# Will this change to a Trainium2 kernel pass its check?

The kernel runs 3 model parts in a row (whispe, codegen350, persimmon) on the 8 cores of one Trainium2 chip. It is written with Tile and Bass and kept as a source tree under src/, which a build step joins into one file. The check builds it, runs it in the instruction-level simulator with the race detector on, and compares the outputs with a reference. The source before the change passes.

## The change

~~~diff
--- a/src/codegen350/plan.py
+++ b/src/codegen350/plan.py
@@ -7,8 +7,8 @@
     | {f"y1{j}": Place(A + 40 * KB + 2 * KB * j, (32, 1024), BF, "hand3", "end") for j in (0, 1)}
 )
 _SMALL = {
-    "a2_nm": Place(A + 44 * KB, (128, 4, 2), BF, "attn2", "attn2"),
-    "a2_rc": Place(A + 44 * KB + 32, (128, 4, 2), F32, "attn2", "attn2"),
+    "a2_nm": Place(A + 48 * KB, (128, 4, 2), BF, "attn2", "attn2"),
+    "a2_rc": Place(A + 48 * KB + 32, (128, 4, 2), F32, "attn2", "attn2"),
     "lm_st": Place(A + 44 * KB + 128, (32, 12), F32, "hand3", "hand3"),
     "lm_mv": Place(A + 44 * KB + 192, (32, 2), F32, "hand3", "hand3"),
     "lm_ve": Place(A + 44 * KB + 224, (32, 8), F32, "hand3", "hand3"),
--- a/src/common/consts.py
+++ b/src/common/consts.py
@@ -2,7 +2,7 @@
 from src.common.types import ALU, AX
 NEG = -(2.0 ** 100)
 LOADED = (16 * 5, 16 * 10, 16 * 5)
-BANK = (6, 4, 0)
+BANK = (6, 0, 0)
 SEMS = ("c_pool", "c_ld0", "c_ld1", "c_ld2", "c_cols", "c_vec", "c_sel")
 IDENT, FILLED, SHAPED = 2, 12, 19
 def _row(k, queue, dst, name, sem):
@@ -18,6 +18,8 @@
     _vectors(k, k.sp, 1)
     for dst, name in (("bo", "whispe_b_o"), ("bd1", "whispe_b_down"), ("bd2", "codegen350_b_down"), ("bd3", "persimmon_b_down")):
         _row(k, k.sp, k.t[dst][:], name, "c_ld1")
+def sp_third(k):
+    k.sp.wait_ge(k.s["a1_av"], 6)
     _vectors(k, k.sp, 2)
 def sp_angles(k):
     for name in ("cos", "sin"):
--- a/src/common/plan.py
+++ b/src/common/plan.py
@@ -1,4 +1,4 @@
-from src.common.arena import CONST, END, RING, B, Place
+from src.common.arena import CONST, END, RING, A, B, Place
 from src.common.types import BF, F32, KB
 _C = CONST
 PLACES = {
@@ -13,8 +13,8 @@
     "spread": Place(_C + 1952, (128, 2, 2, 16, 2), BF),
     "vb": Place(_C + 2208, (128, 8), BF),
     "vrow0": Place(B + 19 * KB, (1, 18 * 128), BF, "start", "norm1"),
-    "vrow1": Place(B + 32 * KB, (1, 40 * 128), BF, "start", "out1"),
-    "vrow2": Place(RING, (1, 40 * 128), BF, "start", "out1"),
+    "vrow1": Place(RING, (1, 40 * 128), BF, "start", "out1"),
+    "vrow2": Place(A + 38 * KB, (1, 40 * 128), BF, "out1", "hand2"),
     "vf": Place(_C + 2432, (128, 104), F32),
     "bv": Place(_C + 2880, (1, 128), BF),
     "hello": Place(_C + 3456, (128, 8, 16), BF),
--- a/src/schedule/first.py
+++ b/src/schedule/first.py
@@ -25,7 +25,10 @@
         stream.issue(k, loads, n)
     consts.sp_angles(k)
     o1.sp_own_rows(k)
-    for n in range(5, 15):
+    for n in range(5, 8):
+        stream.issue(k, loads, n)
+    consts.sp_third(k)
+    for n in range(8, 15):
         stream.issue(k, loads, n)
 def pool(k):
     consts.pool_ident(k)
@@ -34,15 +37,13 @@
     for m in range(6):
         n1.pool_rstd(k, m)
     consts.pool_shape(k)
-    for g in (0, 1):
-        o1.pool_deal(k, g)
-    for g in (0, 1):
-        own.pool_rstd(k, o1.NORM[g])
-        if g:
-            k.pool.wait_ge(k.s["r_e20b"], 16)
-            own.pool_gather(k, o1.NORM[1], "e21", "hall11")
-        else:
-            own.pool_gather_halves(k, o1.NORM[0], "e20", "hall10")
+    o1.pool_deal(k, 0)
+    own.pool_rstd(k, o1.NORM[0])
+    own.pool_gather_halves(k, o1.NORM[0], "e20", "hall10")
+    o1.pool_deal(k, 1)
+    own.pool_rstd(k, o1.NORM[1])
+    k.pool.wait_ge(k.s["r_e20b"], 16)
+    own.pool_gather(k, o1.NORM[1], "e21", "hall11")
     for q in range(4):
         mlp.pool_part(k, q, f"e3{q}", f"land1{q}")
     own.pool_rstd(k, HAND2)
@@ -71,20 +72,21 @@
     n1.lift(k, 5)
     consts.dve_sel(k)
     q1.dve_values(k, 1)
-    consts.dve_columns(k, 1)
-    a1.dve(k)
+    a1.dve_blocks(k)
     u0, u1 = o1.NORM
     own.dve_stats(k, u0)
     own.dve_moments(k, u0)
+    a1.dve_norm(k, 4)
     own.dve_scale(k, u0)
+    a1.dve_norm(k, 5)
     own.dve_lift(k, u0)
     o1.dve_low(k, 0)
+    consts.dve_columns(k, 1)
     own.dve_stats(k, u1)
     own.dve_moments(k, u1)
     own.dve_scale(k, u1)
     own.dve_lift(k, u1)
     o1.dve_low(k, 1)
-    consts.dve_columns(k, 2)
     for g in (0, 1):
         mlp.dve_gain(k, m1.FFN[g])
     for q in range(4):
@@ -95,6 +97,7 @@
     own.dve_stats(k, HAND2)
     own.dve_moments(k, HAND2)
     own.dve_scale(k, HAND2)
+    consts.dve_columns(k, 2)
     own.dve_lift(k, HAND2)
     for q in (4, 5):
         mlp.dve_part(k, q, m1.BANKS[q][1])
@@ -117,11 +120,13 @@
     q1.act_evacuate(k, 0)
     n1.lift(k, 4)
     q1.act_evacuate(k, 1)
-    a1.act(k)
+    a1.act_blocks(k)
     u0, u1 = o1.NORM
     own.act_keep(k, u0)
+    a1.act_lift(k, 4)
     own.act_scale(k, u0)
     own.act_lift(k, u0)
+    a1.act_lift(k, 5)
     own.act_keep(k, u1)
     own.act_scale(k, u1)
     own.act_lift(k, u1)
@@ -163,25 +168,23 @@
     n1.pe_turn(k, 5)
     q1.pe(k, 1)
     q1.pe_values(k, 1)
-    k.pe.wait_ge(k.s["q1_vv"], 1)
+    k.pe.wait_ge(k.s["q1_ev"], 8)
+    k.pe.wait_ge(k.s["q1_pad"], 5)
+    a1.pe_blocks(k)
+    a1.pe_logits(k)
+    k.pe.wait_ge(k.s["a1_mx"], 24)
+    o1.pe(k, 0)
+    a1.pe_mix(k, 4)
+    a1.pe_turn(k, 4)
+    a1.pe_mix(k, 5)
+    own.pe_turn(k, o1.NORM[0])
+    a1.pe_turn(k, 5)
+    k.pe.wait_ge(k.s["ln_lo"], 2)
     consts.pe_columns(k, 1)
-    a1.pe(k)
-    k.pe.wait_ge(k.s["a1_mx"], 24)
-    o1.pe_open(k, 0)
-    a1.pe_last(k, 4)
-    o1.pe_open(k, 1)
-    a1.pe_last(k, 5)
-    for i in (0, 1):
-        o1.pe_half(k, 0, i)
-    o1.pe_half(k, 1, 0)
-    own.pe_turn(k, o1.NORM[0])
-    o1.pe_half(k, 1, 1)
-    k.pe.wait_ge(k.s["ln_lo"], 2)
-    consts.pe_columns(k, 2)
+    o1.pe(k, 1)
     k.pe.wait_ge(k.s["a1_mn"], 6)
     k.pe.wait_ge(k.s["a1_lf"], 6)
     own.pe_turn(k, o1.NORM[1])
-    warm.pe(k, 8, 3)
     big, small = m1.FFN
     k.pe.wait_ge(k.s["ln_lo"], 4)
     k.pe.wait_ge(k.s["ln_ea"], 2)
@@ -192,7 +195,6 @@
             mlp.pe_up(k, big, tile, half)
     k.pe.wait_ge(k.s["w4"], 16)
     k.pe.wait_ge(k.s["ge"], 4)
-    k.pe.wait_ge(k.s["c_vec"], 4)
     for q in range(4):
         if q >= 2:
             k.pe.wait_ge(k.s["da"], q - 1)
@@ -211,8 +213,10 @@
         mlp.pe_up(k, small, tile)
     k.pe.wait_ge(k.s["da"], 4)
     k.pe.wait_ge(k.s["db"], 4)
+    consts.pe_columns(k, 2)
     own.pe_turn(k, HAND2)
     k.pe.wait_ge(k.s["ge"], 8)
+    k.pe.wait_ge(k.s["c_vec"], 4)
     mlp.pe_down(k, small, 0, m1.BANKS[4])
     warm.pe(k, 3, 4)
     k.pe.wait_ge(k.s["da"], 5)
--- a/src/whispe/attention.py
+++ b/src/whispe/attention.py
@@ -2,50 +2,59 @@
 from src.common import warm
 from src.whispe.config import Attn as C
 SEMS = sm.sems(C)
-def pe(k):
-    k.pe.wait_ge(k.s["q1_ev"], 8)
-    k.pe.wait_ge(k.s["q1_vv"], 2)
-    k.pe.wait_ge(k.s["q1_pad"], 5)
+def pe_blocks(k):
     sm.pe_scores(k, C, 0)
-    warm.pe(k, 8, 5)
+    warm.pe(k, 3, 5)
     sm.pe_scores(k, C, 1)
-    warm.pe(k, 5, 5)
-    k.pe.wait_ge(k.s["c_vec"], 3)
-    for b in (0, 1, 2):
+    warm.pe(k, 3, 5)
+    for b in (0, 1):
+        sm.pe_scores(k, C, 2 * b + 2)
         sm.pe_rows(k, C, b)
-        if b < 2:
-            sm.pe_scores(k, C, 2 * b + 2)
         for a in range(6):
             sm.pe_logits(k, C, b, a)
             if b and a == 1:
-                sm.pe_mix(k, C, 2 * b - 2)
-            if b < 2 and a == 2:
+                sm.pe_mix(k, C, 0)
+            if a == 2:
                 sm.pe_scores(k, C, 2 * b + 3)
             if b and a == 3:
-                sm.pe_turn(k, C, 2 * b - 2)
-                sm.pe_mix(k, C, 2 * b - 1)
-        if b:
-            sm.pe_turn(k, C, 2 * b - 1)
-def pe_last(k, n):
+                sm.pe_turn(k, C, 0)
+                sm.pe_mix(k, C, 1)
+    sm.pe_turn(k, C, 1)
+    for n in (2, 3):
+        sm.pe_mix(k, C, n)
+        if n == 2:
+            sm.pe_rows(k, C, 2)
+        sm.pe_turn(k, C, n)
+def pe_logits(k):
+    for a in range(6):
+        sm.pe_logits(k, C, 2, a)
+def pe_mix(k, n):
     sm.pe_mix(k, C, n)
+def pe_turn(k, n):
     sm.pe_turn(k, C, n)
-def dve(k):
+def dve_blocks(k):
     for n in (0, 1, 2, 3):
         sm.dve_max(k, C, n)
     for n in (0, 1):
         sm.dve_max(k, C, n + 4)
         sm.dve_norm(k, C, n)
-    for n in (2, 3, 4, 5):
+    for n in (2, 3):
         sm.dve_norm(k, C, n)
-def act(k):
-    for b in (0, 1, 2):
+def dve_norm(k, n):
+    sm.dve_norm(k, C, n)
+def act_blocks(k):
+    for b in (0, 1):
         sm.act_rows(k, C, b)
         for a in range(6):
             sm.act_exp(k, C, b, a)
             if b and a == 3:
-                sm.act_lift(k, C, 2 * b - 2)
-        if b:
-            sm.act_lift(k, C, 2 * b - 1)
-    for n in (4, 5):
-        sm.act_lift(k, C, n)
+                sm.act_lift(k, C, 0)
+    sm.act_lift(k, C, 1)
+    sm.act_lift(k, C, 2)
+    sm.act_rows(k, C, 2)
+    sm.act_lift(k, C, 3)
+    for a in range(6):
+        sm.act_exp(k, C, 2, a)
+def act_lift(k, n):
+    sm.act_lift(k, C, n)
 
~~~

## Review

The diff changes BANK, adds sp_third with a wait on a1_av, and moves consts.pe_columns and consts.dve_columns for groups 1 and 2. From the diff's src/common/consts.py: which semaphores and banks do the column loads, the PE turn and the DVE copy use, and what do they wait for?

~~~text
$ cat -n src/common/consts.py | sed -n '1,80p'
1	from src.common.plan import STEP, VECTORS
2	from src.common.types import ALU, AX
3	NEG = -(2.0 ** 100)
4	LOADED = (16 * 5, 16 * 10, 16 * 5)
5	BANK = (6, 4, 0)
6	SEMS = ("c_pool", "c_ld0", "c_ld1", "c_ld2", "c_cols", "c_vec", "c_sel")
7	IDENT, FILLED, SHAPED = 2, 12, 19
8	def _row(k, queue, dst, name, sem):
9	    queue.dma_start(dst, k.ins[name].rearrange("(o n) -> o n", o=1)).then_inc(k.s[sem], 16)
10	def _vectors(k, queue, step):
11	    for name, parts, cols, first in VECTORS[step]:
12	        at = first - STEP[step]
13	        _row(k, queue, k.t[f"vrow{step}"][:, 128 * at:128 * (at + parts * cols)], name, f"c_ld{step}")
14	def act_early(k):
15	    _vectors(k, k.act, 0)
16	    _row(k, k.act, k.t["bv"][:], "whispe_b_v", "c_ld0")
17	def sp_late(k):
18	    _vectors(k, k.sp, 1)
19	    for dst, name in (("bo", "whispe_b_o"), ("bd1", "whispe_b_down"), ("bd2", "codegen350_b_down"), ("bd3", "persimmon_b_down")):
20	        _row(k, k.sp, k.t[dst][:], name, "c_ld1")
21	    _vectors(k, k.sp, 2)
22	def sp_angles(k):
23	    for name in ("cos", "sin"):
24	        k.sp.dma_start(k.t[name][:], k.ins["codegen350_" + name].rearrange("(p m) d -> p m d", p=128)).then_inc(k.s["c_ld2"], 16)
25	def pe_columns(k, step):
26	    k.pe.wait_ge(k.s[f"c_ld{step}"], LOADED[step])
27	    for name, parts, cols, first in VECTORS[step]:
28	        for x in range(parts * cols):
29	            h, j, at = x // cols, x % cols, first - STEP[step]
30	            row = k.t[f"vrow{step}"][:, 128 * (at + h * cols):128 * (at + h * cols + cols)]
31	            mm = k.pe.matmul(k.bank[BANK[step]][:, at + x:at + x + 1], row[:, j::cols], k.t["ones"][0:1, 0:1], start=True, stop=True)
32	    mm.then_inc(k.s["c_cols"], 1)
33	def dve_columns(k, step):
34	    bank = k.bank[BANK[step]]
35	    k.dve.wait_ge(k.s["c_cols"], step + 1)
36	    k.dve.tensor_copy(k.t["vf"][:, STEP[step]:STEP[step + 1]], bank[:, 0:STEP[step + 1] - STEP[step]]).then_inc(k.s["c_vec"], 1)
37	    if step == 0:
38	        k.dve.tensor_copy(k.t["vb"][:], bank[:, 8:16]).then_inc(k.s["c_vec"], 1)
39	def pool_ident(k):
40	    s = k.s["c_pool"]
41	    k.pool.memset(k.t["ident"][:], 1.0).then_inc(s, 1)
42	    k.pool.wait_ge(s, 1)
43	    k.pool.affine_select(k.t["ident"][:], k.t["ident"][:], [[-1, 128]], ALU.is_equal, 0.0, base=0, channel_multiplier=1).then_inc(s, 1)
44	def pool_fill(k):
45	    t, s = k.t, k.s["c_pool"]
46	    for name, value in (("half", -0.5), ("ones", 1.0), ("sel", 0.0), ("seltmp", 1.0), ("mask", 0.0), ("maskT", 0.0), ("spread", 1.0)):
47	        k.pool.memset(t[name][:], value).then_inc(s, 1)
48	    k.pool.memset(t["swap"][:, :, 0], -1.0).then_inc(s, 1)
49	    k.pool.memset(t["swap"][:, :, 1], 1.0).then_inc(s, 1)
50	    k.pool.memset(t["cosT"][:], 1.0).then_inc(s, 1)
51	def pool_shape(k):
52	    t, s = k.t, k.s["c_pool"]
53	    k.pool.wait_ge(s, FILLED)
54	    k.pool.affine_select(t["seltmp"][:], t["seltmp"][:], [[1, 16], [16, 8]], ALU.is_equal, 0.0, base=0, channel_multiplier=-1).then_inc(s, 1)
55	    for name, sign in (("mask", 1), ("maskT", -1)):
56	        k.pool.affine_select(t[name][:], t[name][:], [[-sign, 128]], ALU.is_ge, NEG, base=0, channel_multiplier=sign).then_inc(s, 1)
57	    for e in (0, 1):
58	        k.pool.affine_select(t["swap"][:, :, e], t["swap"][:, :, e], [[-2, 64]], ALU.is_equal, 0.0, base=e - 1, channel_multiplier=1).then_inc(s, 1)
59	    k.pool.affine_select(t["spread"][:, :, 0], t["spread"][:, :, 0], [[0, 2], [-1, 16], [0, 2]], ALU.is_equal, 0.0, base=0, channel_multiplier=1).then_inc(s, 1)
60	    k.pool.affine_select(t["spread"][:, :, 1], t["spread"][:, :, 1], [[0, 2], [0, 16], [0, 2]], ALU.is_equal, 0.0, base=-16, channel_multiplier=1).then_inc(s, 1)
61	def dve_sel(k):
62	    k.dve.wait_ge(k.s["c_pool"], FILLED + 1)
63	    with k.nc.allow_low_precision("sums of one 1 and zeros"):
64	        k.dve.tensor_reduce(k.t["sel"][:, 80:96], k.t["seltmp"][:], AX.X, ALU.add).then_inc(k.s["c_sel"], 1)
~~~

Lines 25-38 show pe_columns waits on c_ld of its step and writes BANK[step] without waiting for earlier readers of that bank; dve_columns waits c_cols step+1. Open now: bank 0 reuse, vrow1 and vrow2 overlap, c_vec 3 and 4, engine orders. From the diff's fourth file: what does src/schedule/first.py place around the moved calls on SP, Pool and the first part of DVE?

~~~text
$ cat -n src/schedule/first.py | sed -n '1,80p'
1	from src.codegen350 import attention as a2
2	from src.codegen350 import finish as f2
3	from src.codegen350 import mlp as m2
4	from src.codegen350 import qkv as q2
5	from src.codegen350 import tables as tb
6	from src.common import consts, exchange, mlp, stream, warm
7	from src.common import ownnorm as own
8	from src.common import softmax as sm
9	from src.schedule.common import HAND2, end
10	from src.whispe import attention as a1
11	from src.whispe import finish as f1
12	from src.whispe import fold
13	from src.whispe import mlp as m1
14	from src.whispe import norm_in as n1
15	from src.whispe import outproj as o1
16	from src.whispe import qkv as q1
17	def sp(k, loads):
18	    for m in (0, 1, 2, 3):
19	        n1.sp_tokens(k, m)
20	    stream.issue(k, loads, 0)
21	    for m in (4, 5):
22	        n1.sp_tokens(k, m)
23	    consts.sp_late(k)
24	    for n in (1, 2, 3, 4):
25	        stream.issue(k, loads, n)
26	    consts.sp_angles(k)
27	    o1.sp_own_rows(k)
28	    for n in range(5, 15):
29	        stream.issue(k, loads, n)
30	def pool(k):
31	    consts.pool_ident(k)
32	    consts.pool_fill(k)
33	    exchange.hello(k)
34	    for m in range(6):
35	        n1.pool_rstd(k, m)
36	    consts.pool_shape(k)
37	    for g in (0, 1):
38	        o1.pool_deal(k, g)
39	    for g in (0, 1):
40	        own.pool_rstd(k, o1.NORM[g])
41	        if g:
42	            k.pool.wait_ge(k.s["r_e20b"], 16)
43	            own.pool_gather(k, o1.NORM[1], "e21", "hall11")
44	        else:
45	            own.pool_gather_halves(k, o1.NORM[0], "e20", "hall10")
46	    for q in range(4):
47	        mlp.pool_part(k, q, f"e3{q}", f"land1{q}")
48	    own.pool_rstd(k, HAND2)
49	    own.pool_gather_halves(k, HAND2, "e4", "hall2")
50	    k.pool.wait_ge(k.s["r_e4b"], 16)
51	    for q in (4, 5):
52	        mlp.pool_part(k, q, f"e3{q}", f"land1{q}")
53	    f1.pool_collect(k, 0)
54	    for q in (6, 7):
55	        mlp.pool_part(k, q, f"e5{m2.PIECES[q][0]}", f"land2{m2.PIECES[q][0]}")
56	def dve(k):
57	    q1.dve_pads(k)
58	    n1.dve_moments(k, 0)
59	    n1.dve_moments(k, 1)
60	    n1.dve_scale(k, 0)
61	    n1.dve_moments(k, 2)
62	    consts.dve_columns(k, 0)
63	    n1.dve_moments(k, 3)
64	    n1.lift(k, 1)
65	    fold.dve(k)
66	    n1.lift(k, 3)
67	    n1.dve_moments(k, 4)
68	    n1.dve_moments(k, 5)
69	    n1.dve_scale(k, 5)
70	    q1.dve_values(k, 0)
71	    n1.lift(k, 5)
72	    consts.dve_sel(k)
73	    q1.dve_values(k, 1)
74	    consts.dve_columns(k, 1)
75	    a1.dve(k)
76	    u0, u1 = o1.NORM
77	    own.dve_stats(k, u0)
78	    own.dve_moments(k, u0)
79	    own.dve_scale(k, u0)
80	    own.dve_lift(k, u0)
~~~

Lines 1-80 of first.py cover SP, Pool and the first part of DVE. From the diff's hunks of first.py: in which order do DVE and ACT run around the moved attention and column calls?

~~~text
$ cat -n src/schedule/first.py | sed -n '81,160p'
81	    o1.dve_low(k, 0)
82	    own.dve_stats(k, u1)
83	    own.dve_moments(k, u1)
84	    own.dve_scale(k, u1)
85	    own.dve_lift(k, u1)
86	    o1.dve_low(k, 1)
87	    consts.dve_columns(k, 2)
88	    for g in (0, 1):
89	        mlp.dve_gain(k, m1.FFN[g])
90	    for q in range(4):
91	        mlp.dve_part(k, q, m1.BANKS[q][1])
92	        if q == 2:
93	            tb.dve_tables(k)
94	    q2.dve_pads(k)
95	    own.dve_stats(k, HAND2)
96	    own.dve_moments(k, HAND2)
97	    own.dve_scale(k, HAND2)
98	    own.dve_lift(k, HAND2)
99	    for q in (4, 5):
100	        mlp.dve_part(k, q, m1.BANKS[q][1])
101	    mlp.dve_gain(k, m2.FFN)
102	    for n in (0, 1):
103	        q2.dve_products(k, n)
104	    q2.dve_values(k)
105	    a2.dve(k)
106	    for q in (6, 7):
107	        mlp.dve_part(k, q, m2.PIECES[q][1][1])
108	def act(k):
109	    consts.act_early(k)
110	    n1.act_scale(k, 1)
111	    n1.lift(k, 0)
112	    n1.act_scale(k, 2)
113	    n1.act_scale(k, 3)
114	    n1.lift(k, 2)
115	    fold.act(k)
116	    n1.act_scale(k, 4)
117	    q1.act_evacuate(k, 0)
118	    n1.lift(k, 4)
119	    q1.act_evacuate(k, 1)
120	    a1.act(k)
121	    u0, u1 = o1.NORM
122	    own.act_keep(k, u0)
123	    own.act_scale(k, u0)
124	    own.act_lift(k, u0)
125	    own.act_keep(k, u1)
126	    own.act_scale(k, u1)
127	    own.act_lift(k, u1)
128	    for tile in range(4):
129	        mlp.act_gelu(k, m1.FFN[0], tile)
130	    for q in range(4):
131	        mlp.act_part(k, q, m1.BANKS[q][0])
132	        if q < 2:
133	            tb.act_turned(k, q)
134	    for tile in (0, 1):
135	        mlp.act_gelu(k, m1.FFN[1], tile)
136	    own.act_keep(k, HAND2)
137	    own.act_scale(k, HAND2)
138	    own.act_lift(k, HAND2)
139	    for tile in (2, 3):
140	        mlp.act_gelu(k, m1.FFN[1], tile)
141	    for q in (4, 5):
142	        mlp.act_part(k, q, m1.BANKS[q][0])
143	    q2.act_values(k)
144	    for n in (0, 1):
145	        q2.act_turned(k, n)
146	    a2.act(k)
147	    for tile in range(4):
148	        mlp.act_gelu(k, m2.FFN, tile)
149	        sm.act_lift(k, a2.C, tile)
150	    for q in (6, 7):
151	        mlp.act_part(k, q, m2.PIECES[q][1][0])
152	def pe(k):
153	    k.pe.wait_ge(k.s["c_pool"], 12)
154	    n1.pe_turn(k, 0)
155	    consts.pe_columns(k, 0)
156	    for m in (1, 2, 3):
157	        n1.pe_turn(k, m)
158	    fold.pe(k)
159	    warm.pe(k, 2, 2)
160	    q1.pe(k, 0)
~~~

The orders of DVE and ACT are shown: tb.dve_tables stands at line 93, and the changed dve_columns(2) now comes after it. Hazards open: tables reading cos and sin, vf columns, bank 0, the vrow tiles, a1_av, a2_nm. From the diff's c_vec, c_ld2 and a1_av: who increments and who waits on them over src/?

~~~text
$ grep -rnE 'c_vec|c_ld|c_cols|a1_av|_av"|\["cos"\]|\["sin"\]|\["vf"\]|def vec|VECTORS =|STEP =|"whispe_[a-z_0-9]+", [0-9]|STEP\[' src
src/bringup/base.py:28:def vec(k, name, n, tag):
src/bringup/l1.py:6:    g, b = vec(k, "whispe_g_a", 1024, "l1g"), vec(k, "whispe_b_a", 1024, "l1b")
src/bringup/l1.py:33:    bv = row(k, "whispe_b_v", 128, "bv")
src/bringup/l1.py:48:    wo = weight(k, "whispe_w_o", 8, 1024, "wo", "(k p) n -> p k n")
src/bringup/l1.py:49:    bo = row(k, "whispe_b_o", 1024, "bo")
src/bringup/l1.py:61:    g, b = vec(k, "whispe_g_m", 1024, "l1gm"), vec(k, "whispe_b_m", 1024, "l1bm")
src/bringup/l1.py:70:    wu, bu = weight(k, "whispe_w_up", 8, 512, "wu"), vec(k, "whispe_b_up", 512, "bu")
src/bringup/l1.py:78:    wd, bd = weight(k, "whispe_w_down", 4, 1024, "wd"), row(k, "whispe_b_down", 1024, "bd")
src/common/mlp.py:18:    hall, vf = k.t[f.hall], k.t["vf"]
src/common/mlp.py:19:    k.dve.wait_ge(k.s["c_vec"], 3)
src/common/mlp.py:37:    k.act.wait_ge(k.s["c_vec"], 3)
src/common/mlp.py:43:    k.act.activation(dst, src, ACT.Gelu_apprx_tanh, bias=k.t["vf"][:, f.b_up + tile:f.b_up + tile + 1]).then_inc(k.s["ge"], 1)
src/common/consts.py:6:SEMS = ("c_pool", "c_ld0", "c_ld1", "c_ld2", "c_cols", "c_vec", "c_sel")
src/common/consts.py:12:        at = first - STEP[step]
src/common/consts.py:13:        _row(k, queue, k.t[f"vrow{step}"][:, 128 * at:128 * (at + parts * cols)], name, f"c_ld{step}")
src/common/consts.py:16:    _row(k, k.act, k.t["bv"][:], "whispe_b_v", "c_ld0")
src/common/consts.py:20:        _row(k, k.sp, k.t[dst][:], name, "c_ld1")
src/common/consts.py:24:        k.sp.dma_start(k.t[name][:], k.ins["codegen350_" + name].rearrange("(p m) d -> p m d", p=128)).then_inc(k.s["c_ld2"], 16)
src/common/consts.py:26:    k.pe.wait_ge(k.s[f"c_ld{step}"], LOADED[step])
src/common/consts.py:29:            h, j, at = x // cols, x % cols, first - STEP[step]
src/common/consts.py:32:    mm.then_inc(k.s["c_cols"], 1)
src/common/consts.py:35:    k.dve.wait_ge(k.s["c_cols"], step + 1)
src/common/consts.py:36:    k.dve.tensor_copy(k.t["vf"][:, STEP[step]:STEP[step + 1]], bank[:, 0:STEP[step + 1] - STEP[step]]).then_inc(k.s["c_vec"], 1)
src/common/consts.py:38:        k.dve.tensor_copy(k.t["vb"][:], bank[:, 8:16]).then_inc(k.s["c_vec"], 1)
src/common/plan.py:33:VECTORS = (
src/common/plan.py:34:    (("whispe_g_a", 1, 8, 0), ("whispe_b_a", 1, 8, 8), ("whispe_b_q", 1, 1, 16), ("whispe_b_k", 1, 1, 17)),
src/common/plan.py:35:    (("whispe_g_m", 1, 8, 18), ("whispe_b_m", 1, 8, 26), ("whispe_b_up", 1, 4, 34),
src/common/plan.py:39:STEP = (0, 18, 58, 98)
src/common/softmax.py:75:        k.act.wait_ge(k.s[c.p + "_av"], 2 * b - 2)
src/common/softmax.py:88:    mm.then_inc(k.s[c.p + "_av"], 1)
src/common/softmax.py:91:    k.dve.wait_ge(k.s[c.p + "_av"], n + 1)
src/whispe/fold.py:7:    k.dve.wait_ge(k.s["c_vec"], 2)
src/whispe/fold.py:9:        k.dve.tensor_scalar_mul(k.t["wf1"][:, :, c], k.t["wqkv1"][:, :, c], k.t["vf"][:, g + c:g + c + 1]).then_inc(k.s["q1_wf"], 1)
src/whispe/fold.py:13:    k.pe.wait_ge(k.s["c_vec"], 2)
src/whispe/fold.py:22:    vf, bank = k.t["vf"], k.bank[7]
src/whispe/fold.py:24:    k.act.wait_ge(k.s["c_vec"], 2)
src/whispe/attention.py:13:    k.pe.wait_ge(k.s["c_vec"], 3)
src/persimmon/up.py:8:    vf, g, b = k.t["vf"], COL["persimmon_g_m"], COL["persimmon_b_m"]
src/persimmon/up.py:37:    k.act.activation(k.t[f"rl{tile % 2}"][:], k.bank[BANKS[tile % 4]][:, 0:256], ACT.Relu, bias=k.t["vf"][:, b:b + 1]).then_inc(k.s["u3_rl"], 1)
src/persimmon/up.py:42:    k.dve.scalar_tensor_tensor(out, k.bank[BANKS[tile % 4]][:, 0:256], k.t["vf"][:, b:b + 1], k.t[f"rl{tile % 2}"][:], ALU.add, ALU.mult).then_inc(k.s["u3_sq"], 1)
(42 lines in all)
~~~

The list shows mlp.py:19 and 37 waiting c_vec 3, and no c_ld2 waiter beyond consts.py:26 among the lines shown; two of 42 lines are hidden. LOADED[2] counts cos and sin too. From tb.dve_tables at first.py:93: behind which wait does src/codegen350/tables.py read cos and sin?

~~~text
$ grep -rnE 'wait_ge|cos|sin\b|^def |c_vec|c_ld2' src/codegen350/tables.py
3:def pe_turn(k):
4:    k.pe.wait_ge(k.s["c_ld2"], 16 * 5)
6:    for i, name in enumerate(("cos", "sin")):
11:def act_turned(k, i):
13:        k.act.wait_ge(k.s["tb_tp"], 1)
14:        k.act.wait_ge(k.s["c_pool"], 12)
16:    out = k.t[("cosT", "sinT")[i]][0:16, :].rearrange("a (p m) -> a m p", m=4)
18:def pe_spread(k):
20:    k.pe.wait_ge(k.s["c_pool"], 19)
21:    k.pe.wait_ge(k.s["tb_ev"], 2)
22:    k.pe.matmul(k.bank[6][:], spread[0:17], k.t["cosT"][0:17, :], start=True, stop=True).then_inc(k.s["tb_mm"], 1)
24:def dve_tables(k):
26:        k.dve.wait_ge(k.s["tb_mm"], i + 1)
~~~

From the PE hunks of the diff at lines 163 to 220 of first.py: which PE calls stand between c_vec 4 and the second column turn?

~~~text
$ cat -n src/schedule/first.py | sed -n '160,239p'
160	    q1.pe(k, 0)
161	    n1.pe_turn(k, 4)
162	    q1.pe_values(k, 0)
163	    n1.pe_turn(k, 5)
164	    q1.pe(k, 1)
165	    q1.pe_values(k, 1)
166	    k.pe.wait_ge(k.s["q1_vv"], 1)
167	    consts.pe_columns(k, 1)
168	    a1.pe(k)
169	    k.pe.wait_ge(k.s["a1_mx"], 24)
170	    o1.pe_open(k, 0)
171	    a1.pe_last(k, 4)
172	    o1.pe_open(k, 1)
173	    a1.pe_last(k, 5)
174	    for i in (0, 1):
175	        o1.pe_half(k, 0, i)
176	    o1.pe_half(k, 1, 0)
177	    own.pe_turn(k, o1.NORM[0])
178	    o1.pe_half(k, 1, 1)
179	    k.pe.wait_ge(k.s["ln_lo"], 2)
180	    consts.pe_columns(k, 2)
181	    k.pe.wait_ge(k.s["a1_mn"], 6)
182	    k.pe.wait_ge(k.s["a1_lf"], 6)
183	    own.pe_turn(k, o1.NORM[1])
184	    warm.pe(k, 8, 3)
185	    big, small = m1.FFN
186	    k.pe.wait_ge(k.s["ln_lo"], 4)
187	    k.pe.wait_ge(k.s["ln_ea"], 2)
188	    k.pe.wait_ge(k.s["ln_eb"], 2)
189	    k.pe.wait_ge(k.s["w3"], 16)
190	    for half in (0, 1):
191	        for tile in range(4):
192	            mlp.pe_up(k, big, tile, half)
193	    k.pe.wait_ge(k.s["w4"], 16)
194	    k.pe.wait_ge(k.s["ge"], 4)
195	    k.pe.wait_ge(k.s["c_vec"], 4)
196	    for q in range(4):
197	        if q >= 2:
198	            k.pe.wait_ge(k.s["da"], q - 1)
199	            k.pe.wait_ge(k.s["db"], q - 1)
200	        mlp.pe_down(k, big, q, m1.BANKS[q])
201	        if q == 0:
202	            tb.pe_turn(k)
203	        if q == 2:
204	            tb.pe_spread(k)
205	    k.pe.wait_ge(k.s["tb_out"], 2)
206	    f1.pe_residual(k, 0)
207	    for tile in (0, 1):
208	        mlp.pe_up(k, small, tile)
209	    f1.pe_sum(k, 0)
210	    for tile in (2, 3):
211	        mlp.pe_up(k, small, tile)
212	    k.pe.wait_ge(k.s["da"], 4)
213	    k.pe.wait_ge(k.s["db"], 4)
214	    own.pe_turn(k, HAND2)
215	    k.pe.wait_ge(k.s["ge"], 8)
216	    mlp.pe_down(k, small, 0, m1.BANKS[4])
217	    warm.pe(k, 3, 4)
218	    k.pe.wait_ge(k.s["da"], 5)
219	    k.pe.wait_ge(k.s["db"], 5)
220	    mlp.pe_down(k, small, 1, m1.BANKS[5])
221	    warm.pe(k, 3, 4)
222	    k.pe.wait_ge(k.s["da"], 6)
223	    k.pe.wait_ge(k.s["db"], 6)
224	    k.pe.wait_ge(k.s["w5"], 64)
225	    for half in (0, 1):
226	        q2.pe(k, half)
227	    k.pe.wait_ge(k.s["w6"], 16)
228	    mlp.pe_up(k, m2.FFN, 0)
229	    for n in (0, 1):
230	        q2.pe_rotate(k, n)
231	    q2.pe_values(k)
232	    mlp.pe_up(k, m2.FFN, 1)
233	    a2.pe_first_scores(k)
234	    k.pe.wait_ge(k.s["ln_na"], 3)
235	    k.pe.wait_ge(k.s["ln_nc"], 3)
236	    mlp.pe_up(k, m2.FFN, 2)
237	    a2.pe_block(k, 0)
238	    mlp.pe_up(k, m2.FFN, 3)
239	    a2.pe_block(k, 1)
~~~

Lines tables.py:4 and first.py:202 answer the cos and sin question: PE waits c_ld2 80 before the turn, so that hazard is closed. Now pe_columns(2) on bank 0 runs right before own.pe_turn(HAND2). From first.py:9 the name HAND2 comes from src/schedule/common.py: which banks does it hold?

~~~text
$ cat -n src/schedule/common.py | sed -n '1,60p'
1	from src.codegen350 import attention as a2
2	from src.codegen350 import finish as f2
3	from src.codegen350 import mlp as m2
4	from src.codegen350 import qkv as q2
5	from src.codegen350 import tables as tb
6	from src.common import consts, mlp, ownnorm
7	from src.common.sems import PARTS, RING
8	from src.persimmon import down as d3
9	from src.persimmon import finish as f3
10	from src.persimmon import up as u3
11	from src.whispe import attention as a1
12	from src.whispe import finish as f1
13	from src.whispe import fold
14	from src.whispe import mlp as m1
15	from src.whispe import norm_in as n1
16	from src.whispe import outproj as o1
17	from src.whispe import qkv as q1
18	LOCAL = RING + PARTS + ("sent", "end1", "end2", "end3") + consts.SEMS + ownnorm.SEMS + mlp.SEMS
19	LOCAL += n1.SEMS + fold.SEMS + q1.SEMS + a1.SEMS + o1.SEMS + f1.SEMS + tb.SEMS + q2.SEMS + a2.SEMS + f2.SEMS + u3.SEMS + f3.SEMS
20	REMOTE = ("r_hello",) + o1.REMOTE + m1.REMOTE + f1.REMOTE + q2.REMOTE + m2.REMOTE + f2.REMOTE + u3.REMOTE + d3.REMOTE + f3.REMOTE
21	HAND2 = ownnorm.Own(2, (0, 64), (6, 7), (2, 3), "y0", "own2", "ln")
22	def end(k, name):
23	    for engine in (k.pe, k.act, k.dve, k.pool):
24	        engine.drain().then_inc(k.s[name], 1)
~~~

The banks of HAND2 are set in src/schedule/common.py, and bank 0 hangs on how they are used. From first.py:7 own is src/common/ownnorm.py: which banks and bytes do pe_turn and the lifts write and read, and does pe_turn wait for any DVE read of that bank?

~~~text
$ cat -n src/common/ownnorm.py | sed -n '1,80p'
1	from typing import NamedTuple
2	from src.common.exchange import gather
3	from src.common.types import ACT, ALU, BF, EPS
4	SEMS = ("ln_x", "ln_st", "ln_ag", "ln_ve", "ln_pw", "ln_hi", "ln_nb", "ln_na", "ln_nc", "ln_tp", "ln_ea", "ln_eb", "ln_lo")
5	class Own(NamedTuple):
6	    u: int
7	    rows: tuple
8	    x: tuple
9	    turned: tuple
10	    keep: str
11	    own: str
12	    scratch: str
13	    @property
14	    def r(self):
15	        return slice(*self.rows)
16	def dve_stats(k, o):
17	    st = k.t[o.scratch + "_st"]
18	    k.dve.wait_ge(k.s["ln_x"], 2 * o.u + 1)
19	    k.dve.bn_stats(st[o.r, 0:6], k.bank[o.x[0]][o.r, :])
20	    k.dve.wait_ge(k.s["ln_x"], 2 * o.u + 2)
21	    k.dve.bn_stats(st[o.r, 6:12], k.bank[o.x[1]][o.r, :]).then_inc(k.s["ln_st"], 1)
22	def dve_moments(k, o):
23	    mv, ve = k.t[o.scratch + "_mv"], k.t[o.scratch + "_ve"]
24	    k.dve.wait_ge(k.s["ln_st"], o.u + 1)
25	    k.dve.bn_aggr(mv[o.r], k.t[o.scratch + "_st"][o.r]).then_inc(k.s["ln_ag"], 1)
26	    k.dve.wait_ge(k.s["ln_ag"], o.u + 1)
27	    k.dve.tensor_scalar_add(ve[o.r, 0:1], mv[o.r, 1:2], EPS).then_inc(k.s["ln_ve"], 1)
28	def pool_rstd(k, o):
29	    k.pool.wait_ge(k.s["ln_ve"], o.u + 1)
30	    rs, ve = k.t[o.scratch + "_rs"], k.t[o.scratch + "_ve"]
31	    k.pool.tensor_tensor(rs[o.r, 0:1], ve[o.r, 0:1], k.t["half"][o.r, 0:1], ALU.pow).then_inc(k.s["ln_pw"], 1)
32	def act_keep(k, o):
33	    k.act.wait_ge(k.s["ln_st"], o.u + 1)
34	    for i in (0, 1):
35	        k.act.copy(k.t[o.keep][o.r, 512 * i:512 * i + 512], k.bank[o.x[i]][o.r, :]).then_inc(k.s["ln_hi"], 1)
36	def dve_scale(k, o):
37	    mv, rs, nb = (k.t[o.scratch + x] for x in ("_mv", "_rs", "_nb"))
38	    k.dve.wait_ge(k.s["ln_pw"], o.u + 1)
39	    k.dve.tensor_scalar(nb[o.r, 0:1], mv[o.r, 0:1], rs[o.r, 0:1], -1.0, ALU.mult, ALU.mult).then_inc(k.s["ln_nb"], 1)
40	    k.dve.wait_ge(k.s["ln_hi"], 2 * o.u + 1)
41	    k.dve.tensor_scalar(k.t[o.scratch + "_n"][o.r, 0:512], k.bank[o.x[0]][o.r, :], mv[o.r, 0:1], rs[o.r, 0:1], ALU.subtract, ALU.mult).then_inc(k.s["ln_na"], 1)
42	def act_scale(k, o):
43	    if o.u:
44	        k.act.wait_ge(k.s["ln_tp"], 2 * o.u)
45	    k.act.wait_ge(k.s["ln_nb"], o.u + 1)
46	    rs, nb = k.t[o.scratch + "_rs"], k.t[o.scratch + "_nb"]
47	    k.act.activation(k.t[o.scratch + "_n"][o.r, 512:1024], k.bank[o.x[1]][o.r, :], ACT.Identity, bias=nb[o.r, 0:1], scale=rs[o.r, 0:1]).then_inc(k.s["ln_nc"], 1)
48	def pe_turn(k, o):
49	    k.pe.wait_ge(k.s["ln_na"], o.u + 1)
50	    k.pe.wait_ge(k.s["ln_nc"], o.u + 1)
51	    n, ng = k.t[o.scratch + "_n"], o.rows[1] - o.rows[0]
52	    for c in range(8):
53	        out = k.bank[o.turned[c // 4]][:].bitcast(BF)[:, ng * (c % 4):ng * (c % 4) + ng]
54	        tp = k.pe.transpose(out, n[o.r, c::8], k.t["ident"][o.r, o.r])
55	        if c % 4 == 3:
56	            tp.then_inc(k.s["ln_tp"], 1)
57	def act_lift(k, o):
58	    ng = o.rows[1] - o.rows[0]
59	    k.act.wait_ge(k.s["ln_tp"], 2 * o.u + 1)
60	    src = k.bank[o.turned[0]][:].bitcast(BF)[:, 0:4 * ng].rearrange("p (c t) -> p c t", c=4)
61	    k.act.copy(k.t[o.own][:, 0:4], src).then_inc(k.s["ln_ea"], 1)
62	def dve_lift(k, o):
63	    ng = o.rows[1] - o.rows[0]
64	    k.dve.wait_ge(k.s["ln_tp"], 2 * o.u + 2)
65	    src = k.bank[o.turned[1]][:].bitcast(BF)[:, 0:4 * ng].rearrange("p (c t) -> p c t", c=4)
66	    k.dve.tensor_copy(k.t[o.own][:, 4:8], src).then_inc(k.s["ln_eb"], 1)
67	def pool_gather(k, o, name, hall):
68	    k.pool.wait_ge(k.s["ln_ea"], o.u + 1)
69	    k.pool.wait_ge(k.s["ln_eb"], o.u + 1)
70	    gather(k, name, k.t[hall][:].rearrange("p r c t -> p r (c t)"), k.t[o.own][:].rearrange("p c t -> p (c t)"))
71	def pool_gather_halves(k, o, name, hall):
72	    n = 4 * (o.rows[1] - o.rows[0])
73	    dst, src = k.t[hall][:].rearrange("p r c t -> p r (c t)"), k.t[o.own][:].rearrange("p c t -> p (c t)")
74	    for half, lifted in enumerate(("ln_ea", "ln_eb")):
75	        k.pool.wait_ge(k.s[lifted], o.u + 1)
76	        gather(k, name + "ab"[half], dst[:, :, n * half:n * half + n], src[:, n * half:n * half + n])
~~~

o1.NORM gives the banks of the first two norms. From first.py:15 o1 is src/whispe/outproj.py: which banks do pe, pe_half and NORM use, what does pe(k, 1) wait for, and who reads the banks that pe_columns(1) writes?

~~~text
$ cat -n src/whispe/outproj.py | sed -n '1,75p'
1	from concourse import bass
2	from src.common.exchange import deal
3	from src.common.ownnorm import Own
4	from src.common.types import ALU
5	from src.whispe.config import OWN, ROWS
6	SEMS = ("xo",)
7	REMOTE = ("r_e10", "r_e11")
8	NORM = tuple(Own(g, ROWS[g], (4 * g, 4 * g + 1), (4 * g + 2, 4 * g + 3), "x1h", f"own1{g}", "ln") for g in (0, 1))
9	def sp_own_rows(k):
10	    pid = k.sp.partition_id()
11	    for j in range(3):
12	        k.sp.dma_start(k.t["xo"][32 * j:32 * j + 32], k.ins["whispe_x"][bass.ds(pid * 32 + 256 * j, 32), :]).then_inc(k.s["xo"], 16)
13	def pool_deal(k, g):
14	    k.pool.wait_ge(k.s["a1_lf"], 6 if g else 4)
15	    deal(k, f"e1{g}", k.t[f"mixR1{g}"][:], k.t[f"mixT1{g}"][:])
16	def pe_open(k, g):
17	    r = slice(*ROWS[g])
18	    if g == 0:
19	        k.pe.wait_ge(k.s["xo"], 48)
20	    else:
21	        k.pe.wait_ge(k.s["a1_ex"], 18)
22	    for i in (0, 1):
23	        out, cols = k.bank[4 * g + i][r, :], slice(512 * i, 512 * i + 512)
24	        k.pe.matmul(out, k.t["ones"][0:1, 0:OWN[g]], k.t["bo"][:, cols], start=True, stop=False)
25	        k.pe.matmul(out, k.t["ident"][0:r.stop, r], k.t["xo"][0:r.stop, cols], start=False, stop=False)
26	def pe_half(k, g, i):
27	    r, cols = slice(*ROWS[g]), slice(512 * i, 512 * i + 512)
28	    if g == 0 and i == 0:
29	        k.pe.wait_ge(k.s["w1"], 16)
30	        k.pe.wait_ge(k.s["w2"], 16)
31	    if i == 0:
32	        k.pe.wait_ge(k.s[f"r_e1{g}"], 16)
33	    for c in range(8):
34	        mm = k.pe.matmul(k.bank[4 * g + i][r, :], k.t[f"mixR1{g}"][:, c], k.t[f"wo1{c // 4}"][:, c % 4, cols], start=False, stop=c == 7)
35	    mm.then_inc(k.s["ln_x"], 1)
36	def pe(k, g):
37	    pe_open(k, g)
38	    pe_half(k, g, 0)
39	    pe_half(k, g, 1)
40	def dve_low(k, g):
41	    r = slice(*ROWS[g])
42	    k.dve.wait_ge(k.s["ln_nc"], g + 1)
43	    for i in (0, 1):
44	        cols = slice(512 * i, 512 * i + 512)
45	        k.dve.tensor_tensor(k.t["x1l"][r, cols], k.bank[4 * g + i][r, :], k.t["x1h"][r, cols], ALU.subtract).then_inc(k.s["ln_lo"], 1)
~~~

HAND2 turns into banks 2 and 3, and ln_lo 2 follows the bank 0 reads of dve_low(0), so those two orders are closed. Open: MLP banks against pe_columns(2), and neighbours of vrow1, vrow2 and a2_nm. From the diff's Place lines and BANKS: which tiles are named with A and RING, in which phases, and which banks does BANKS in src/whispe/mlp.py name?

~~~text
$ grep -rnE 'Place\((A|RING)\b|BANKS =|FFN =|PHASES|^(A|RING|END)\b.*=|"hand2",|"norm1",|f\.up\b|\.banks|"w[0-9]", *\(|UP =' src
src/common/arena.py:5:STAGES = ("start", "norm1", "qkv1", "attn1", "out1", "mlp1", "hand2", "qkv2", "attn2", "mlp2", "hand3", "mlp3", "end")
src/common/plan.py:17:    "vrow2": Place(RING, (1, 40 * 128), BF, "start", "out1"),
src/common/plan.py:31:    "y0": Place(RING + 8 * KB, (96, 1024), BF, "hand2", "end"),
src/common/plan.py:32:} | {f"part{i}": Place(RING + 2 * KB * i, (128, 1024), BF, "mlp1", "end") for i in range(4)}
src/common/sems.py:1:RING = tuple(f"w{i}" for i in range(10))
src/whispe/mlp.py:5:FFN = (
src/whispe/mlp.py:9:BANKS = ((0, 1), (2, 3), (0, 1), (2, 3), (0, 1), (0, 1))
src/whispe/plan.py:7:    | {"hT": Place(_a + 18 * KB, (128, 8, 768), BF, "norm1", "qkv1")}
src/persimmon/config.py:2:_UP = tuple((f"wu3{n}", slice(None), "persimmon_w_up", "(s p k) n -> s p k n", dict(s=2, p=128), (n // 2, slice(None), slice(4 * (n % 2), 4 * (n % 2) + 4)), (128, 4, 1024)) for n in range(4))
src/persimmon/plan.py:6:    "hT3": Place(A + 9 * KB, (128, 16, 256), BF, "hand3", "mlp3"),
src/persimmon/plan.py:13:    "got21": Place(A + KB, (64, 8, 512), BF, "hand3", "end"),
src/persimmon/up.py:4:BANKS = (6, 7, 4, 5)
src/codegen350/mlp.py:5:FFN = Ffn(2, 64, "hall2", ("e4a", "e4b"), COL["codegen350_g_a"], COL["codegen350_b_a"], "wu2", COL["codegen350_b_up"],
src/codegen350/plan.py:4:    {f"{n}2{h}": Place(A + 13 * KB + KB * i, (128, 512), BF, "hand2", "attn2") for i, (n, h) in enumerate((n, h) for n in "qk" for h in (0, 1))}
src/codegen350/plan.py:5:    | {n: Place(A + 9 * KB + KB * i, (128, 512), BF, "qkv2", "qkv2") for i, n in enumerate(("qC", "qS", "kC", "kS"))}
src/codegen350/plan.py:6:    | {f"land2{m}": Place(A + 32 * KB + 2 * KB * m, (128, 1024), BF, "mlp2", "hand3") for m in range(4)}
src/codegen350/plan.py:7:    | {f"y1{j}": Place(A + 40 * KB + 2 * KB * j, (32, 1024), BF, "hand3", "end") for j in (0, 1)}
src/codegen350/plan.py:10:    "a2_nm": Place(A + 44 * KB, (128, 4, 2), BF, "attn2", "attn2"),
src/codegen350/plan.py:11:    "a2_rc": Place(A + 44 * KB + 32, (128, 4, 2), F32, "attn2", "attn2"),
src/codegen350/plan.py:12:    "lm_st": Place(A + 44 * KB + 128, (32, 12), F32, "hand3", "hand3"),
src/codegen350/plan.py:13:    "lm_mv": Place(A + 44 * KB + 192, (32, 2), F32, "hand3", "hand3"),
src/codegen350/plan.py:14:    "lm_ve": Place(A + 44 * KB + 224, (32, 8), F32, "hand3", "hand3"),
src/codegen350/plan.py:15:    "lm_rs": Place(A + 44 * KB + 256, (32, 8), F32, "hand3", "hand3"),
src/codegen350/plan.py:16:    "lm_nb": Place(A + 44 * KB + 288, (32, 8), F32, "hand3", "hand3"),
src/codegen350/plan.py:17:    "lm_n": Place(A + 46 * KB, (32, 1024), BF, "hand3", "hand3"),
src/codegen350/plan.py:20:    "own2": Place(A, (128, 8, 64), BF, "hand2", "qkv2"),
src/codegen350/plan.py:21:    "hall2": Place(A + KB, (128, 8, 8, 64), BF, "hand2", "mlp2"),
src/codegen350/plan.py:22:    "vT": Place(A + 17 * KB, (128, 512), BF, "qkv2", "qkv2"),
src/codegen350/plan.py:23:    "v2": Place(A + 18 * KB, (128, 4, 2, 66), BF, "hand2", "attn2"),
src/codegen350/plan.py:24:    "pT20": Place(A + 20 * KB, (128, 2, 896), BF, "attn2", "attn2"),
src/codegen350/plan.py:25:    "pT21": Place(A + 24 * KB, (128, 2, 384), BF, "attn2", "attn2"),
src/codegen350/plan.py:26:    "mix2": Place(A + 26 * KB, (128, 2, 128), BF, "attn2", "attn2"),
src/codegen350/plan.py:27:    "mixT2": Place(A + 27 * KB, (128, 4, 128), BF, "attn2", "mlp2"),
src/codegen350/plan.py:28:    "hid2": Place(A + 28 * KB, (128, 4, 4, 128), BF, "mlp2", "mlp2"),
src/codegen350/finish.py:6:BANKS = ((4, 5), (0, 1))
~~~

The tiles named with A and RING are printed; part0 to part3 and y0 start after out1, and BANKS in src/whispe/mlp.py names banks 0 to 3, but the FFN bank lines are not shown, and of the whispe tiles on base _a only hT is. From whispe/plan.py:7 and whispe/mlp.py:5: which tiles lie within A+38 to A+48 KB, and which banks has FFN?

~~~text
$ grep -rnE '_a \+|^_a|Place\(|Ffn\(|^    Ffn|COL\["whispe|^    .*\(\([0-9], [0-9]|SMALL|^    \("w|wo1[01{]|Attn = |^FFN|^BANKS|Load' src/whispe
src/whispe/config.py:10:_WO = tuple((f"wo1{h}", _ALL, "whispe_w_o", "(r p) n -> p r n", dict(p=128), (_ALL, slice(4 * h, 4 * h + 4)), (128, 4, 1024)) for h in (0, 1))
src/whispe/config.py:24:    pieces = (((0, 0, 512), (1, 0, 512), (0, 512, 768), (1, 512, 768)),) * 6
src/whispe/config.py:27:    keys = ((0, 1, 2, 3, 4, 5),) * 6
src/whispe/mlp.py:4:_VEC = (COL["whispe_g_m"], COL["whispe_b_m"], "wu1", COL["whispe_b_up"])
src/whispe/mlp.py:5:FFN = (
src/whispe/mlp.py:6:    Ffn(0, 64, "hall10", ("e20a", "e20b"), *_VEC, ((4, 0), (5, 0), (6, 0), (7, 0)), "hid10", "wd1"),
src/whispe/mlp.py:7:    Ffn(1, 32, "hall11", ("e21", "e21"), *_VEC, ((4, 0), (4, 256), (5, 0), (5, 256)), "hid11", "wd1"),
src/whispe/mlp.py:9:BANKS = ((0, 1), (2, 3), (0, 1), (2, 3), (0, 1), (0, 1))
src/whispe/plan.py:3:_a, _b = A, B
src/whispe/plan.py:5:    {f"x{m}": Place(_a + 2 * KB * m, (128, 1024), BF, "start", "norm1") for m in range(6)}
src/whispe/plan.py:6:    | {f"n{m}": Place(_a + 12 * KB + 2 * KB * m, (128, 1024), BF, "start", "norm1") for m in range(3)}
src/whispe/plan.py:7:    | {"hT": Place(_a + 18 * KB, (128, 8, 768), BF, "norm1", "qkv1")}
src/whispe/plan.py:8:    | {f"{n}1{h}": Place(_a + 30 * KB + 1536 * i, (128, 768), BF, "start", "attn1")
src/whispe/plan.py:11:        "v1": Place(_a + 36 * KB, (128, 6, 2, 66), BF, "start", "attn1"),
src/whispe/plan.py:12:        "pT10": Place(_a + 38 * KB, (128, 2, 1536), BF, "attn1", "attn1"),
src/whispe/plan.py:13:        "pT11": Place(_a + 44 * KB, (128, 2, 1536), BF, "attn1", "attn1"),
src/whispe/plan.py:14:        "mix1": Place(_a + 50 * KB, (128, 2, 128), BF, "attn1", "attn1"),
src/whispe/plan.py:15:        "n1_st": Place(_a + 51 * KB, (128, 6, 12), F32, "start", "norm1"),
src/whispe/plan.py:16:        "n1_mv": Place(_a + 51 * KB + 288, (128, 6, 2), F32, "start", "norm1"),
src/whispe/plan.py:17:        "n1_ve": Place(_a + 51 * KB + 352, (128, 8), F32, "start", "norm1"),
src/whispe/plan.py:18:        "n1_rs": Place(_a + 51 * KB + 384, (128, 8), F32, "start", "norm1"),
src/whispe/plan.py:19:        "n1_nb": Place(_a + 51 * KB + 576, (128, 8), F32, "start", "norm1"),
src/whispe/plan.py:20:        "qb1": Place(_a + 51 * KB + 608, (128, 2), F32, "start", "qkv1"),
src/whispe/plan.py:21:        "vb1": Place(_a + 51 * KB + 640, (1, 128), BF, "start", "qkv1"),
src/whispe/plan.py:22:        "wf1": Place(_b + 13 * KB, (128, 3, 8, 128), BF, "start", "qkv1"),
src/whispe/plan.py:23:        "a1_mx": Place(_a + 51 * KB + 416, (128, 6, 2, 2), F32, "attn1", "attn1"),
src/whispe/plan.py:24:        "a1_nm": Place(_a + 51 * KB + 512, (128, 6, 2), BF, "attn1", "attn1"),
src/whispe/plan.py:25:        "a1_rc": Place(_a + 51 * KB + 544, (128, 6, 2), F32, "attn1", "attn1"),
src/whispe/plan.py:28:        "mixT10": Place(_b, (128, 8, 64), BF, "attn1", "out1"),
src/whispe/plan.py:29:        "mixT11": Place(_b + 1024, (128, 8, 32), BF, "attn1", "out1"),
src/whispe/plan.py:30:        "mixR10": Place(_b + 1536, (128, 8, 64), BF, "attn1", "out1"),
src/whispe/plan.py:31:        "mixR11": Place(_b + 2560, (128, 8, 32), BF, "attn1", "out1"),
src/whispe/plan.py:32:        "xo": Place(_b + 3 * KB, (96, 1024), BF, "start", "out1"),
src/whispe/plan.py:33:        "x1h": Place(_b + 5 * KB, (96, 1024), BF, "out1", "hand3"),
src/whispe/plan.py:34:        "x1l": Place(_b + 7 * KB, (96, 1024), BF, "out1", "hand3"),
src/whispe/plan.py:35:        "ln_n": Place(_b + 9 * KB, (96, 1024), BF, "out1", "hand2"),
src/whispe/plan.py:36:        "own10": Place(_b + 11 * KB, (128, 8, 64), BF, "out1", "mlp1"),
src/whispe/plan.py:37:        "own11": Place(_b + 12 * KB, (128, 8, 32), BF, "out1", "mlp1"),
src/whispe/plan.py:38:        "hall10": Place(_b + 13 * KB, (128, 8, 8, 64), BF, "out1", "mlp1"),
src/whispe/plan.py:39:        "hall11": Place(_b + 21 * KB, (128, 8, 8, 32), BF, "out1", "hand2"),
(51 lines in all)
~~~

FFN uses banks 4 to 7 and BANKS banks 0 to 3, so pe_columns(2) on bank 0 behind da and db 4 is closed; pT10 and pT11 fill A+38 to A+50 KB and share A+38 to A+48 KB with vrow2, behind a1_av 6. The diff drops q1_vv 2 before warm.pe(k, 3, 5): which bank does the warm call write, and who increments and waits on a1_mx?

~~~text
$ grep -rnE 'bank\[[^o]|q1_vv|"_mx"|^    [a-z_]+ = \(+[0-9]|def pe\(k, [a-z]+, [a-z]+' src
src/common/warm.py:1:def pe(k, count, bank):
src/common/warm.py:4:        k.pe.matmul(k.bank[bank][:].rearrange("p (a b) -> p a b", a=4), k.t["ident"][:], rhs, start=True, stop=True)
src/common/mlp.py:28:    out = k.bank[bank][:, col:col + 8 * f.tokens].rearrange("p (r t) -> p r t", r=8)
src/common/mlp.py:41:    src = k.bank[bank][:, col:col + 8 * f.tokens].rearrange("p (r m i) -> p r m i", r=8, m=n)
src/common/mlp.py:47:        cols, out = slice(512 * half, 512 * half + 512), k.bank[banks[half]][:]
src/common/mlp.py:57:    k.act.copy(k.t[f"part{q % 4}"][:, 0:512], k.bank[bank][:]).then_inc(k.s["da"], 1)
src/common/mlp.py:62:    k.dve.tensor_copy(k.t[f"part{q % 4}"][:, 512:1024], k.bank[bank][:]).then_inc(k.s["db"], 1)
src/common/consts.py:31:            mm = k.pe.matmul(k.bank[BANK[step]][:, at + x:at + x + 1], row[:, j::cols], k.t["ones"][0:1, 0:1], start=True, stop=True)
src/common/consts.py:34:    bank = k.bank[BANK[step]]
src/common/consts.py:36:    k.dve.tensor_copy(k.t["vf"][:, STEP[step]:STEP[step + 1]], bank[:, 0:STEP[step + 1] - STEP[step]]).then_inc(k.s["c_vec"], 1)
src/common/consts.py:38:        k.dve.tensor_copy(k.t["vb"][:], bank[:, 8:16]).then_inc(k.s["c_vec"], 1)
src/common/softmax.py:13:            k.pe.wait_ge(k.s[c.p + "_mx"], i - len(c.sbanks) + 1)
src/common/softmax.py:14:        rows, bank = slice(64 * h, 64 * h + 64), k.bank[c.sbanks[i % len(c.sbanks)]]
src/common/softmax.py:16:        mm = k.pe.matmul(bank[:, 0:k1 - k0], q[rows, 128 * m:128 * m + 128], keys[rows, k0:k1], start=True, stop=not c.causal)
src/common/softmax.py:18:            mm = k.pe.matmul(bank[:, k1 - k0 - 128:k1 - k0], k.t["ident"][:], k.t["mask"][:], start=False, stop=True)
src/common/softmax.py:25:        src = k.bank[c.sbanks[i % len(c.sbanks)]][:, 0:k1 - k0]
src/common/softmax.py:27:            k.dve.tensor_reduce(nm[:, n, h:h + 1], src, AX.X, ALU.max, negate=True).then_inc(k.s[c.p + "_mx"], 1)
src/common/softmax.py:29:            mx = k.t[c.p + "_mx"]
src/common/softmax.py:30:            k.dve.tensor_reduce(mx[:, n, h, r // 2:r // 2 + 1], src, AX.X, ALU.max).then_inc(k.s[c.p + "_mx"], 1)
src/common/softmax.py:32:        k.dve.wait_ge(k.s[c.p + "_mx"], count * (n + 1))
src/common/softmax.py:33:        k.dve.tensor_reduce(nm[:, n], k.t[c.p + "_mx"][:, n], AX.X, ALU.max, negate=True).then_inc(k.s[c.p + "_nm"], 1)
src/common/softmax.py:36:    bank, nm = k.bank[c.lbanks[r0 % 2]], k.t[c.p + "_nm"]
src/common/softmax.py:38:        k.pe.wait_ge(k.s[c.p + "_mx"], len(c.pieces[0]) * (2 * b + 2))
src/common/softmax.py:46:            mm = k.pe.matmul(bank[pad:pad + 1, 128 * u:128 * u + 128], nm[:, 2 * b + u, h:h + 1], k.t["ident"][:], start=True, stop=True)
src/common/softmax.py:49:    bank, j = k.bank[c.lbanks[first_run(c, b) % 2]], c.blocks[b]
src/common/softmax.py:53:        k.act.copy(k.t[f"q{c.layer}{h}"][pad, 256 * j:256 * j + 256], bank[pad, 0:256]).then_inc(k.s[c.p + "_re"], 1)
src/common/softmax.py:57:    bank, q, keys = k.bank[c.lbanks[r % 2]], k.t[f"q{c.layer}{h}"], k.t[f"k{c.layer}{h}"]
src/common/softmax.py:65:        mm = k.pe.matmul(bank[:, at:at + w], keys[:, 128 * kt:128 * kt + 128], q[:, q1:q1 + w], start=True, stop=not masked)
src/common/softmax.py:67:            mm = k.pe.matmul(bank[:, at:at + 128], k.t["ident"][:], k.t["maskT"][:], start=False, stop=True)
src/common/softmax.py:77:    k.act.activation(k.t[f"pT{c.layer}{b % 2}"][:, h, col:col + width], k.bank[c.lbanks[r % 2]][:, 0:width], ACT.Exp, scale=SCALE).then_inc(k.s[c.p + "_ex"], 1)
src/common/softmax.py:80:    pT, v, bank = k.t[f"pT{c.layer}{b % 2}"], k.t[f"v{c.layer}"], k.bank[c.mbank]
src/common/softmax.py:87:            mm = k.pe.matmul(bank[:, 128 * h:128 * h + 65], pT[:, h, p:p + 128], v[:, kt, h, 0:65], start=kt == 0, stop=kt == c.keys[n][-1])
src/common/softmax.py:90:    bank, rc = k.bank[c.mbank][:, 0:256].rearrange("p (h e) -> p h e", h=2), k.t[c.p + "_rc"]
src/common/softmax.py:92:    k.dve.reciprocal(rc[:, n], bank[:, :, 64]).then_inc(k.s[c.p + "_rc"], 1)
src/common/softmax.py:97:    k.dve.tensor_tensor(out, bank[:, :, 0:64], rc[:, n].unsqueeze(2).broadcast_to([128, 2, 64]), ALU.mult).then_inc(k.s[c.p + "_mn"], 1)
src/common/softmax.py:102:    k.pe.transpose(k.bank[c.tbank][:].bitcast(BF)[:, 0:128], k.t[f"mix{c.layer}"][:, n % 2], k.t["ident"][:]).then_inc(k.s[c.p + "_tr"], 1)
src/common/softmax.py:106:    k.act.copy(out, k.bank[c.tbank][:].bitcast(BF)[:, 0:128].rearrange(pattern, **sizes)).then_inc(k.s[c.p + "_lf"], 1)
src/whispe/config.py:20:    tiles = (0, 1, 2, 3, 4, 5)
src/whispe/config.py:21:    blocks = (0, 1, 2)
src/whispe/config.py:24:    pieces = (((0, 0, 512), (1, 0, 512), (0, 512, 768), (1, 512, 768)),) * 6
(95 lines in all)
~~~

Line warm.py:4 shows that warm writes the bank passed to it; softmax.py:38 shows a PE wait on an _mx semaphore, without the branch or the function around it. The lines printed did not show the values banks, or sbanks and lbanks, nor who increments q1_vv. That hazard stays open, as do the stream gates of loads 5 to 7. The question for the run: do these open points hold?

## Verdict

1. The change moves column turns 1 and 2 later, puts turn 1 on bank 0, loads vrow2 into A+38 to A+48 KB behind a1_av 6, and interleaves attention with o1.
2. Turn 1: ln_lo 2 (outproj.py:45) follows the bank 0 reads of dve_low(0). The next printed writer is pe_down with BANKS[0] (whispe/mlp.py:9); ge 4 stands before it, and mlp.py:37 puts c_vec 3 before gelu. Closed.
3. Turn 2: da 4 and db 4 cover the part reads of bank 0. HAND2 turns into banks 2 and 3 (common.py:21, ownnorm.py:53), so its turn does not overwrite the columns before dve_columns(2); PE and DVE both put columns before turn or lift. c_vec 4 now guards pe_down with BANKS[4]. Closed.
4. vrow2 overlaps pT10 and pT11; softmax.py:80-88 reads them before incrementing a1_av. Those reads are closed; whispe plan lines past the cut were not seen.
5. cos and sin: tables.py:4 keeps c_ld2 80. Closed.
6. o1.pe(0) needs a1_lf 4, from lifts before its wait; norms 4 and 5 follow mixes 4 and 5. No cycle was found in these orders.
7. Open: q1_vv 2 is dropped before warm on bank 5. If values(1) lies there, a race fires; its bank was not read. Also open: stream gates of loads 5 to 7 ahead of sp_third.
8. The dropped wait weighs most; the kernel likely passes.

Forecast: passes.

## The check

~~~text
tile_stack_whispe_codegen350_persimmon.py: 39 modules, 1677 lines
Relative error of output 0 in the simulator: 3.503e-03
Relative error of output 1 in the simulator: 4.930e-03
Relative error of output 2 in the simulator: 5.715e-03
1 passed
~~~

## What the pass rests on

The run passed, so the open points of q1_vv and the stream gates did no harm in it, though the output does not show why. The wait on a1_av in sp_third is the candidate. From stream.issue in first.py: what does a load wait for before it starts?

~~~text
$ grep -rnE . src/common/stream.py
1:from typing import NamedTuple
2:from src.common.arena import SLOT, SLOTS, WEIGHTS, Place
3:from src.common.types import BF
4:class Load(NamedTuple):
5:    parts: tuple
6:    first: str
7:    last: str
8:    credit: tuple = ()
9:def places(loads):
10:    out = {}
11:    for n, load in enumerate(loads):
12:        at = WEIGHTS + SLOT * (n % SLOTS)
13:        for name, *_, shape in load.parts:
14:            if name not in out:
15:                out[name] = Place(at, shape, BF, load.first, load.last)
16:                at += out[name].bytes
17:        assert at <= WEIGHTS + SLOT * (n % SLOTS + 1), n
18:    return out
19:def issue(k, loads, n):
20:    load = loads[n]
21:    for name, value in load.credit:
22:        k.sp.wait_ge(k.s[name], value)
23:    for name, to, source, pattern, sizes, cut, _ in load.parts:
24:        view = k.ins[source].rearrange(pattern, **sizes)
25:        k.sp.dma_start(k.t[name][to], view[cut]).then_inc(k.s[f"w{n % SLOTS}"], 16)
~~~

Lines stream.py:21-25 show that a load waits for the credits of its Load and then starts its parts on SP; any credits of loads 5 to 7 are set elsewhere. From Load at stream.py:4: where do the Load entries over src/ come from, and is SLOTS above 8?

~~~text
$ grep -rnE 'Load\(|credit|^SLOTS|SLOTS =|LOADS =' src
src/main.py:28:    loads = tuple(stream.Load(*x) for x in c1.LOADS + c2.LOADS + c3.LOADS)
src/common/arena.py:4:SLOT, SLOTS = 8 * KB, 10
src/common/stream.py:4:class Load(NamedTuple):
src/common/stream.py:8:    credit: tuple = ()
src/common/stream.py:21:    for name, value in load.credit:
src/whispe/config.py:11:LOADS = (
src/persimmon/config.py:4:LOADS = (
src/codegen350/config.py:5:LOADS = (
~~~

arena.py:4 gives 10 slots of 8 KB, and the loads come from the LOADS of three configs, but no credit was shown. From main.py:28 and codegen350/config.py:5: which credits do the codegen350 loads carry?

~~~text
$ cat -n src/codegen350/config.py | sed -n '1,40p'
1	T, OWN = 512, 64
2	_ALL = slice(None)
3	_QKVO = tuple((f"w{n}2", _ALL, f"codegen350_w_{n}", "(p k) n -> p k n", dict(p=128), (), (128, 8, 128)) for n in "qkv")
4	_QKVO += (("wo2", _ALL, "codegen350_w_o", "p n -> p n", {}, (), (128, 1024)),)
5	LOADS = (
6	    (_QKVO, "start", "mlp2"),
7	    ((("wu2", _ALL, "codegen350_w_up", "(p k) n -> p k n", dict(p=128), (), (128, 8, 512)),), "start", "mlp2"),
8	    ((("wd2", _ALL, "codegen350_w_down", "(p f) n -> p f n", dict(p=128), (), (128, 4, 1024)),), "start", "mlp2"),
9	)
10	class Attn:
11	    p, layer, causal = "a2", "2", True
12	    tiles, blocks, parts = (2, 3, 0, 1), (1, 0), 1
13	    sbanks, lbanks, mbank, tbank = (0, 1), (2, 3), 0, 1
14	    pieces = tuple(((0, 0, 128 * m + 128), (1, 0, 128 * m + 128)) for m in tiles)
15	    runs = (
16	        tuple((h, run) for h in (0, 1) for run in (
17	            ((0, 0, 0, 256, False), (1, 256, 0, 256, False)),
18	            ((2, 512, 0, 256, True), (3, 768, 128, 128, True)),
19	        )),
20	        tuple((h, ((0, 0, 0, 256, True), (1, 256, 128, 128, True))) for h in (0, 1)),
21	    )
22	    keys = ((0, 1, 2), (0, 1, 2, 3), (0,), (0, 1))
23	    @staticmethod
24	    def column(n, kt):
25	        last = 3 if n < 2 else 1
26	        return 256 * kt + (0 if kt == last else 128 * (n % 2))
27	    @staticmethod
28	    def lifted(k, n):
29	        j, c0 = Attn.tiles[n] // 2, 4 * (Attn.tiles[n] % 2)
30	        out = k.t["mixT2"][:, 2 * j:2 * j + 2, 16 * c0:16 * c0 + 64].rearrange("p u (c i) -> p c u i", c=4)
31	        return out, "p (c u i) -> p c u i", dict(c=4, u=2)
~~~

The codegen350 list at lines 5-9 holds three loads without a credit; counted after five whispe loads, likely numbers 5 to 7, they hold SP back by no wait of their own. The a1_av wait is then likely what keeps vrow2 out of pT10 and pT11. Does the kernel fail once that wait is gone?

In sp_third (src/common/consts.py) SP waits a1_av 6 before loading vrow2 into A+38 to A+48 KB. pT10 at A+38 KB and pT11 at A+44 KB hold the exponentials there, written by ACT (softmax.py:77) and read by the PE mixes that increment a1_av (softmax.py:80-88). Without the wait, the load is likely free to run before or during attention, with nothing ordering it against those writes and reads in row 0. The race detector should report it; otherwise pe_columns(2) should read exponentials.

~~~diff
--- a/src/common/consts.py
+++ b/src/common/consts.py
@@ -19,7 +19,6 @@
     for dst, name in (("bo", "whispe_b_o"), ("bd1", "whispe_b_down"), ("bd2", "codegen350_b_down"), ("bd3", "persimmon_b_down")):
         _row(k, k.sp, k.t[dst][:], name, "c_ld1")
 def sp_third(k):
-    k.sp.wait_ge(k.s["a1_av"], 6)
     _vectors(k, k.sp, 2)
 def sp_angles(k):
     for name in ("cos", "sin"):
~~~

Data race: the race detector likely raises RaceCondition between the DMA write of vrow2 and an ACT write of pT10 or pT11, or a PE read of them.

~~~text
tile_stack_whispe_codegen350_persimmon.py: 39 modules, 1676 lines
E   concourse.bass_interp.WorkerRaceCondition: Worker process crashed during simulation: 1 (exit code 1), 2 (exit code 1), 3 (exit code 1), 4 (exit code 1), 5 (exit code 1), 6 (exit code 1), 7 (exit code 1), 8 (exit code 1)
E   Worker 1 raised bass_rust.RaceCondition: Single-core race (core 0)
E   WRITE(timed_kernel/vrow2_106) without proper synchronization with prior op READ(timed_kernel/pT10_159) which is PE instruction #230, but this WRITE is only synchronized with PE instructions through #0. The current op is SDMA packets on HWDGE queue of SP (qSPDynamicHW) engines 0 (#34 on engine 0).
E   Prior Instruction I-1219 :  PE Matmult wait:S[a1_ex]>=6 out=[dt.float32@bank6_set:[[512, 128], [1, 65]]] in=[dt.bfloat16@timed_kernel/v1_158_set:[[792, 128], [1, 65]], dt.bfloat16@timed_kernel/pT10_159_set:[[3072, 128], [1, 128]]] start_tensor_calc=True stop_tensor_calc=False tile_size=(128, 128) tile_position=(0, 0)  layer=timed_kernel
E   Current Instruction I-281 :  SP DMACopy out=[dt.bfloat16@timed_kernel/vrow2_106_set:[[5120, 1], [1, 2048]]] in=[dt.bfloat16@persimmon_g_m_set:[[2048, 1], [1, 2048]]] queue=qSPDynamicHW mode=Copy oob_is_err=True cce_op=AluOpType.bypass single_packet=False ant_dge_precooked=True  update:S[c_ld2]+=16 layer=timed_kernel
E   Prior READ AP: PhysicalAccessPattern(ap=[[3072, 128], [1, 128]], offset=0, dtype=dt.bfloat16, dynamic_ap_info=None, memref='timed_kernel/pT10_159', memsetref='timed_kernel/pT10_159_set', shape_register=None, bass_ap=None)
E   Current WRITE AP: PhysicalAccessPattern(ap=[[5120, 1], [1, 2048]], offset=0, dtype=dt.bfloat16, dynamic_ap_info=None, memref='timed_kernel/vrow2_106', memsetref='timed_kernel/vrow2_106_set', shape_register=None, bass_ap=None)
E   Shadow view of prior READ:491
E   Shadow view of current WRITE:583
E   Prior Instruction Traceback:
E     File "test_sim_stack_whispe_codegen350_persimmon.py", line 1161, in test_tile_stack_whispe_codegen350_persimmon
E       _rtest()
E     File "test_sim_stack_whispe_codegen350_persimmon.py", line 867, in test_tile_stack_whispe_codegen350_persimmon
E       _ret = tile_stack_whispe_codegen350_persimmon_kernel(tc, ins, outs)
E     File "src/main.py:38, in tile_stack_whispe_codegen350_persimmon_kernel
E       schedule_first__emit(k, loads)
E     File "src/schedule/first.py:256, in schedule_first__emit
E       schedule_first__pe(k)
E     File "src/schedule/first.py:173, in schedule_first__pe
E       whispe_attention__pe_blocks(k)
E     File "src/whispe/attention.py:16, in whispe_attention__pe_blocks
E       common_softmax__pe_mix(k, whispe_config__Attn, 0)
E     File "src/common/softmax.py:87, in common_softmax__pe_mix
E       mm = k.pe.matmul(bank[:, 128 * h:128 * h + 65], pT[:, h, p:p + 128], v[:, kt, h, 0:65], start=kt == 0, stop=kt == c.keys[n][-1])
E   Current Instruction Traceback:
E     File "test_sim_stack_whispe_codegen350_persimmon.py", line 1161, in test_tile_stack_whispe_codegen350_persimmon
E       _rtest()
E     File "test_sim_stack_whispe_codegen350_persimmon.py", line 867, in test_tile_stack_whispe_codegen350_persimmon
E       _ret = tile_stack_whispe_codegen350_persimmon_kernel(tc, ins, outs)
E     File "src/main.py:38, in tile_stack_whispe_codegen350_persimmon_kernel
E       schedule_first__emit(k, loads)
E     File "src/schedule/first.py:252, in schedule_first__emit
E       schedule_first__sp(k, loads)
E     File "src/schedule/first.py:30, in schedule_first__sp
E       common_consts__sp_third(k)
E     File "src/common/consts.py:22, in common_consts__sp_third
E       common_consts___vectors(k, k.sp, 2)
E     File "src/common/consts.py:13, in common_consts___vectors
E       common_consts___row(k, queue, k.t[f"vrow{step}"][:, 128 * at:128 * (at + parts * cols)], name, f"c_ld{step}")
E     File "src/common/consts.py:9, in common_consts___row
E       queue.dma_start(dst, k.ins[name].rearrange("(o n) -> o n", o=1)).then_inc(k.s[sem], 16)
E   caused by RuntimeError: in instruction I-281: OpDebugInfo(OpDebugInfoData { op_name: None, tensorizer_id: None, filename: Some("tile_stack_whispe_codegen350_persimmon.py"), lineno: Some(696), bass_funcname: Some("common_consts___row"), kernel_name: Some("test_tile_stack_whispe_codegen350_persimmon:timed_kernel"), 
E   (The other workers' errors are in this exception's `raised`, and on stderr.)
1 failed
~~~

## Why

In src/common/plan.py the change puts vrow2 at A+38 KB, over bytes of pT10 and pT11, which src/whispe/plan.py places from A+38 and A+44 KB. In src/common/consts.py, sp_third makes SP wait for a1_av 6 before it loads vrow2; pe_mix in src/common/softmax.py increments a1_av on its last matmul. With that wait the kernel passed; with only that wait removed, worker 1 raised RaceCondition between the vrow2 write on SP's queue and a PE read of pT10 in pe_mix. The runs do not isolate the move of turn 1 to bank 0, the dropped q1_vv waits or the engine orders.

In these runs, loading vrow2 over pT10 failed without the a1_av wait and held behind a1_av 6, while the source before the change, which passes, has vrow2 at RING and no such wait.

Read before the verdict: src/common/consts.py:1-80, src/schedule/first.py:1-80, src/schedule/first.py:81-160, src/schedule/first.py:160-239, src/schedule/common.py:1-60, src/common/ownnorm.py:1-80, src/whispe/outproj.py:1-75.
